# Will this change to a Trainium2 kernel pass its check?

The kernel runs 3 model parts in a row (aimv2, helium, llama1b) on the 8 cores of one Trainium2 chip. It is written with Tile and Bass and kept as a source tree under src/, which a build step joins into one file. The check builds it, runs it in the instruction-level simulator with the race detector on, and compares the outputs with a reference. The source before the change passes.

## The change

~~~diff
--- a/src/common/arena.py
+++ b/src/common/arena.py
@@ -20,12 +20,12 @@
     rows=(0, 1, 2, 3), q=4, k=5, v=6, table=7,
     scores=(0, 1, 2, 3), weights=(4, 7), mix=(5, 6), project=(7, 1, 2, 3),
     gate=(4, 4, 6, 4), up=(5, 5, 7, 5), hidden=(0, 1), down=((6, 7), (2, 3), (2, 3), (2, 3)),
-    fold=(2, 6, 2, 0), out=(2, 3, 0, 3),
+    fold=(2, 6, 2, 0), out=(2, 3, 3, 3),
 )
 HELIUM = SimpleNamespace(
     norm=(1, 0), raw=(6, 6, 4), swapped=(7, 7, 5), scores=((6, 7), (6, 7), (4, 5)), weights=(0, 1), project=(2, 6, 7),
 )
-LLAMA1B = SimpleNamespace(chain=3, qkv=2, past=2, values=2, keys=(2, 3, 4, 5))
+LLAMA1B = SimpleNamespace(chain=3, qkv=2, past=2, values=2, keys=(6, 7, 4, 5))
 class Arena:
     def __init__(self, nc, stack):
         self.nc = nc
--- a/src/helium/loads.py
+++ b/src/helium/loads.py
@@ -13,8 +13,7 @@
     k.stream.load("load_angles", loads)
 def load_front(k, b, after):
     low, high = rows(k, b, 0), rows(k, b, 1)
-    k.stream.load("load_helium", low[:1] + high, after=after)
-    k.stream.load("load_helium_kv", low[1:], queue="scalar", after=after)
+    k.stream.load("load_helium", [low[0], low[1], high[0], low[2], high[1], high[2]], after=after)
 def load_back(k, b, after):
     src = k.ins["helium_w_o"][:, :].rearrange("(k p) c -> p k c", p=P)
     k.stream.load("load_helium_o", pieces(b.wo, b.wo[:], src, 8), after=after)
--- a/src/schedule.py
+++ b/src/schedule.py
@@ -96,23 +96,21 @@
         (turn, a, 3), (rotate, b, 0), (own, a, b, 0), (warm, 4, 3),
         (scores, b, 0, 0), (scores, b, 0, 1), (fold, a, 2), (send_z, a, 2), (warm, 4, 3), (divide, b, 0, 0), (weights, b, 0, 0, dve), (warm, 4, 1),
         (divide, b, 0, 1), (weights, b, 0, 1, dve), (warm, 4, 1), *mix(0),
-        (down, a, 3, dve, act), (send_down, a, 3), (a_up.squares, a, 0, act), (up, a, 0, 0), (a_fold.rows, a, 1),
-        (sq, a, b, 1, dve), (products, a, b, 1, 0), (sums, b, 1), (roots, b, 1), (products, a, b, 1, 1), (rounded, b, 1), (values, b, 1),
-        (a_up.sums, a, 0), (a_up.roots, a, 0),
+        (down, a, 3, dve, act), (send_down, a, 3), (a_up.squares, a, 0, act), (up, a, 0, 0), keys[0], (a_up.sums, a, 0), (a_up.roots, a, 0),
+        (up, a, 0, 1), (a_up.activate, a, 0), keys[1], (a_fold.rows, a, 1), (turn, a, 0), (warm, 3, 1),
         (h_project.run, b, 0), (l_loads.load_front, c, [b.mixR[0]]), (l_loads.load_cache, c, "k", [1], [b.mixR[0]]),
-        (swap, b, 1), (l_enter.pick, b, c), (l_enter.send, c), (table, b, 1), (rotate, b, 1), (own, a, b, 1),
-        (scores, b, 1, 0), (scores, b, 1, 1), keys[0], (fold, a, 3), (send_z, a, 3), keys[1], (up, a, 0, 1), (a_fold.rows, a, 2),
-        (l_enter.gain, c), (l_loads.load_cache, c, "v", [0, 1], [c.xR]), (l_loads.load_back, c, [c.xR]),
-        (divide, b, 1, 0), (divide, b, 1, 1), (l_qkv.products, c, 0), (l_enter.sums, c), (l_enter.roots, c), (a_up.activate, a, 0),
-        (l_qkv.tables, c), (l_qkv.scale_tables, c), (l_qkv.products, c, 1),
-        (l_qkv.rotate, c), (weights, b, 1, 0, act), (weights, b, 1, 1, act), keys[2], keys[3],
-        (l_scores.spread, c), *mix(1), (turn, a, 0), (a_fold.rows, a, 3), (outputs.send_first, a, b), (l_scores.scores, c), (sq, a, b, 2, dve),
+        (sq, a, b, 1, dve), (l_enter.pick, b, c), (l_enter.send, c), (products, a, b, 1, 0), (sums, b, 1), (roots, b, 1), (products, a, b, 1, 1),
+        (rounded, b, 1), (values, b, 1), (fold, a, 3), (send_z, a, 3), (swap, b, 1), (table, b, 1), keys[2], (a_fold.rows, a, 2),
+        (l_enter.gain, c), (l_loads.load_cache, c, "v", [0, 1], [c.xR]), (l_loads.load_back, c, [c.xR]), (rotate, b, 1), (own, a, b, 1),
+        (l_qkv.products, c, 0), (l_enter.sums, c), (l_enter.roots, c), (l_qkv.tables, c), (l_qkv.scale_tables, c), (l_qkv.products, c, 1),
+        (l_qkv.rotate, c), keys[3], (scores, b, 1, 0), (scores, b, 1, 1),
+        (l_scores.spread, c), (a_fold.rows, a, 3), (outputs.send_first, a, b), (warm, 2, 2), (l_scores.scores, c), (sq, a, b, 2, dve),
         (l_scores.exponents, c), (products, a, b, 2, 0), (sums, b, 2), (roots, b, 2), (products, a, b, 2, 1), (l_scores.divide, c), (rounded, b, 2),
         (l_mix.turn, c), (table, b, 2), (swap, b, 2), (values, b, 2),
-        (l_mix.values, c), (rotate, b, 2), (own, a, b, 2), (warm, 6, 2), (l_mix.lift, c), (l_mix.send, c),
-        (scores, b, 2, 0), (scores, b, 2, 1), (down, a, 0, dve, act), (send_down, a, 0), (divide, b, 2, 0), (divide, b, 2, 1),
-        (weights, b, 2, 0, dve), (weights, b, 2, 1, act), *mix(2), (outputs.store_first, a, b), (l_project.run, b, c), (h_project.run, b, 1), (fold, a, 0),
-        (a_fold.rows, a, 0), (warm, 3, 2), (h_project.run, b, 2),
+        (l_mix.values, c), (rotate, b, 2), (own, a, b, 2), (divide, b, 1, 0), (divide, b, 1, 1), (warm, 6, 2), (l_mix.lift, c), (l_mix.send, c),
+        (scores, b, 2, 0), (scores, b, 2, 1), (weights, b, 1, 0, dve), (weights, b, 1, 1, act), *mix(1), (divide, b, 2, 0), (divide, b, 2, 1),
+        (down, a, 0, dve, act), (send_down, a, 0), (weights, b, 2, 0, dve), (weights, b, 2, 1, act), *mix(2), (outputs.store_first, a, b),
+        (l_project.run, b, c), (h_project.run, b, 1), (fold, a, 0), (a_fold.rows, a, 0), (warm, 3, 2), (h_project.run, b, 2),
         (outputs.send_last, a, b, c), (outputs.store_last, a, b, c),
     ]
 
~~~

## Review

The diff changes bank tuples in src/common/arena.py, a load order in src/helium/loads.py and the step list in src/schedule.py. This read opens src/common/arena.py whole: what do the numbers in out, keys, scores and project name, and how does the arena guard a bank that is used again?

~~~text
$ cat -n src/common/arena.py | sed -n '1,80p'
1	from types import SimpleNamespace
2	from src.common.types import BF16, F32, P
3	SLAB = 207 * 1024
4	BANKS = 8
5	K = 1024
6	ENTRY, ENTRY_KEYS, ENTRY_END = 0, 16 * K, 24 * K
7	WEIGHTS1, WEIGHTS1_END = 24 * K, 49 * K
8	WORK1, WORK1_END = 49 * K, 88 * K
9	SOFTMAX1 = WORK1
10	HEADS1 = WORK1 + 8 * K
11	HIDDEN1, HIDDEN1_END = WORK1 + 12 * K, WORK1 + 12 * K + 7040
12	DOWN1 = WORK1_END - 11 * K
13	WEIGHTS2, WEIGHTS2_END = 88 * K, 112 * K
14	TWIN2, TWIN2_END = WEIGHTS2 + 8 * K, WEIGHTS2 + 16 * K
15	WORK2, WORK2_END = 112 * K, 132 * K
16	CONSTS, CONSTS_END = 132 * K, 136 * K
17	RECEIVE, RECEIVE_END = 136 * K, 206 * K
18	assert RECEIVE_END <= SLAB
19	AIMV2 = SimpleNamespace(
20	    rows=(0, 1, 2, 3), q=4, k=5, v=6, table=7,
21	    scores=(0, 1, 2, 3), weights=(4, 7), mix=(5, 6), project=(7, 1, 2, 3),
22	    gate=(4, 4, 6, 4), up=(5, 5, 7, 5), hidden=(0, 1), down=((6, 7), (2, 3), (2, 3), (2, 3)),
23	    fold=(2, 6, 2, 0), out=(2, 3, 0, 3),
24	)
25	HELIUM = SimpleNamespace(
26	    norm=(1, 0), raw=(6, 6, 4), swapped=(7, 7, 5), scores=((6, 7), (6, 7), (4, 5)), weights=(0, 1), project=(2, 6, 7),
27	)
28	LLAMA1B = SimpleNamespace(chain=3, qkv=2, past=2, values=2, keys=(2, 3, 4, 5))
29	class Arena:
30	    def __init__(self, nc, stack):
31	        self.nc = nc
32	        self.slab = stack.enter_context(nc.sbuf_tensor("slab", [P, SLAB // 2], BF16))
33	        self.base = nc.sbuf_base - SLAB
34	        self.bank = [stack.enter_context(nc.psum_tensor(f"bank{i}", [P, 512], F32)) for i in range(BANKS)]
35	        self.used = {}
36	    def place(self, name, shape, dtype, at, end=SLAB):
37	        size = 2 if dtype == BF16 else 4
38	        for n in shape[1:]:
39	            size *= n
40	        assert at % 64 == 0 and at + size <= end, (name, at, size, end)
41	        tensor = self.nc.alloc_sbuf_tensor_at(name, list(shape), dtype, offset=self.base + at)
42	        self.used[name] = (at, at + size)
43	        return tensor, -(-(at + size) // 64) * 64
44	    def lay(self, places, at, end, prefix=""):
45	        out = {}
46	        for name, (shape, dtype) in places.items():
47	            out[name], at = self.place(prefix + name, shape, dtype, at, end)
48	        return out, at
49	def wide(bank):
50	    return bank.bitcast(BF16)
~~~

Numbers index eight PSUM banks (line 34); nothing here guards reuse, and place asserts the alignment and the end (line 40) but no overlap, so SBUF regions such as HIDDEN1, inside WORK1, may overlay others. From the third hunk: what do keys, mix, fold and the step order mean in src/schedule.py?

~~~text
$ cat -n src/schedule.py | sed -n '38,117p'
38	        with exchange.opened(tc, a.received + b.received + c.received, 32) as k.exchange, tc.manual_schedule():
39	            play(k, "enter", enter(k, a, b, c))
40	            play(k, "aimv2", aimv2(k, a, b, c))
41	            play(k, "helium", helium(k, a, b, c))
42	def enter(k, a, b, c):
43	    dve = k.dve
44	    turn, copy, squares = a_norm.turn, a_norm.copy, a_norm.squares
45	    return [
46	        (a_loads.load_entry, a),
47	        (consts.first,), CUT,
48	        (a_loads.load_index,), (a_loads.load_mlp, a), (h_loads.load_angles, b),
49	        (warm, 7, 4), (turn, a, 0), (copy, a, 0, dve), (squares, a, 0), (warm, 7, 3), CUT,
50	        (gains.turn, 7, 1), CUT,
51	        (turn, a, 1), (copy, a, 1, dve), (squares, a, 1), (turn, a, 2), (copy, a, 2, dve), (squares, a, 2),
52	        (turn, a, 3), (copy, a, 3, dve), (squares, a, 3), (warm, 7, 1), (a_norm.roots, a), (l_loads.load_cache, c, "k", [0], []),
53	        (a_loads.load_own, a),
54	        (consts.rest,), (h_weights.constants, b), CUT,
55	    ]
56	def aimv2(k, a, b, c):
57	    act, dve = k.act, k.dve
58	    scores, exponents, weights, copy, mix, send_mix = a_att.scores, a_att.exponents, a_att.weights, a_att.copy, a_att.mix, a_att.send
59	    project, send_x1 = a_project.run, a_project.send
60	    gain = lambda lane, w, tiles: (a_up.gains, a, lane, w, tiles)
61	    scale = lambda lane, half, tiles: (h_weights.scale, b, lane, half, tiles)
62	    sq, up, sums, roots = a_up.squares, a_up.products, a_up.sums, a_up.roots
63	    activate, turn, down, send_down = a_up.activate, a_up.turn, a_down.run, a_down.send
64	    queries, keys, values = a_qkv.copy_queries, a_qkv.copy_keys, a_qkv.copy_values
65	    return [
66	        (a_qkv.gains_qk, a), (a_qkv.gains_v, a), (a_norm.diagonals, a), (a_qkv.products_qk, a),
67	        (a_qkv.products_v, a, range(6)), (queries, a, 1, 1), (keys, a), (queries, a, 2, 2),
68	        (scores, a, 1), (a_qkv.products_v, a, (6, 7)), (scores, a, 2), (scores, a, 3), (exponents, a, 1), (values, a),
69	        (queries, a, 0, 1), (scores, a, 0), (exponents, a, 2),
70	        (warm, 4, 2), (weights, a, 1), (exponents, a, 3), (warm, 5, 2), (copy, a, 1, dve), (mix, a, 1), (send_mix, a, 1),
71	        (weights, a, 2), (warm, 6, 1), (copy, a, 2, act), (exponents, a, 0), (mix, a, 2), (send_mix, a, 2),
72	        (weights, a, 3), (warm, 5, 2), (copy, a, 3, dve), (mix, a, 3), (send_mix, a, 3),
73	        (gains.turn, 4, 2), (weights, a, 0), (warm, 6, 1), (copy, a, 0, act), (warm, 4, 3),
74	        (project, a, 1), (send_x1, a, 1), gain(dve, a.wg, range(3)), (mix, a, 0),
75	        (project, a, 2), (send_x1, a, 2), (send_mix, a, 0), gain(dve, a.wg, range(3, 8)), gain(act, a.wu, range(2)),
76	        (project, a, 3), (send_x1, a, 3), gain(dve, a.wu, range(4, 8)), gain(act, a.wu, range(2, 4)), (warm, 4, 6),
77	        (sq, a, 1, dve), (h_loads.load_front, b, [a.x1R[1]]),
78	        (up, a, 1, 0), (sums, a, 1), (roots, a, 1), (up, a, 1, 1), (activate, a, 1),
79	        (up, a, 2, 0), (sq, a, 2, dve), (turn, a, 1), (h_weights.twice, b), (sums, a, 2), (roots, a, 2), (warm, 2, 1),
80	        (down, a, 1, dve, act), (send_down, a, 1),
81	        (up, a, 2, 1), scale(dve, 0, range(5)), (activate, a, 2), (sq, a, 3, act), (up, a, 3, 0), scale(dve, 0, (5, 6, 7)),
82	        (sums, a, 3), (roots, a, 3), (turn, a, 2), scale(act, 1, (0,)), (project, a, 0), scale(dve, 1, (5, 6, 7)), (warm, 2, 3),
83	        (a_fold.run, a, 1), (a_fold.send, a, 1), (send_x1, a, 0), scale(act, 1, (1, 2, 3)), (down, a, 2, act, act), (send_down, a, 2), scale(act, 1, (4,)),
84	        (h_weights.add_up, b, (0, 1, 2, 3, 5, 6, 7, 4)), (up, a, 3, 1), (h_weights.angles, b, (7, 6)), (activate, a, 3), (warm, 7, 1),
85	    ]
86	def helium(k, a, b, c):
87	    act, dve = k.act, k.dve
88	    scores, divide, weights, keys = h_att.scores, h_att.divide, h_att.weights, l_cache.steps(k, c)
89	    up, turn, down, send_down, fold, send_z = a_up.products, a_up.turn, a_down.run, a_down.send, a_fold.run, a_fold.send
90	    sq, products, sums, roots, rounded = h_norm.squares, h_qkv.products, h_norm.sums, h_norm.roots, h_qkv.rounded
91	    swap, values, table, rotate, own = h_qkv.swap, h_qkv.values, h_norm.table, h_qkv.rotate, h_project.own_columns
92	    mix = lambda t: [(h_att.mix, b, t, 0), (h_att.mix, b, t, 1), (h_att.send, b, t)]
93	    return [
94	        (sq, a, b, 0, act), (h_loads.load_back, b, [a.zR[0]]), (l_loads.load_queries, c, [a.zR[0]]),
95	        (products, a, b, 0, 0), (sums, b, 0), (roots, b, 0), (products, a, b, 0, 1), (rounded, b, 0), (values, b, 0), (swap, b, 0), (table, b, 0),
96	        (turn, a, 3), (rotate, b, 0), (own, a, b, 0), (warm, 4, 3),
97	        (scores, b, 0, 0), (scores, b, 0, 1), (fold, a, 2), (send_z, a, 2), (warm, 4, 3), (divide, b, 0, 0), (weights, b, 0, 0, dve), (warm, 4, 1),
98	        (divide, b, 0, 1), (weights, b, 0, 1, dve), (warm, 4, 1), *mix(0),
99	        (down, a, 3, dve, act), (send_down, a, 3), (a_up.squares, a, 0, act), (up, a, 0, 0), (a_fold.rows, a, 1),
100	        (sq, a, b, 1, dve), (products, a, b, 1, 0), (sums, b, 1), (roots, b, 1), (products, a, b, 1, 1), (rounded, b, 1), (values, b, 1),
101	        (a_up.sums, a, 0), (a_up.roots, a, 0),
102	        (h_project.run, b, 0), (l_loads.load_front, c, [b.mixR[0]]), (l_loads.load_cache, c, "k", [1], [b.mixR[0]]),
103	        (swap, b, 1), (l_enter.pick, b, c), (l_enter.send, c), (table, b, 1), (rotate, b, 1), (own, a, b, 1),
104	        (scores, b, 1, 0), (scores, b, 1, 1), keys[0], (fold, a, 3), (send_z, a, 3), keys[1], (up, a, 0, 1), (a_fold.rows, a, 2),
105	        (l_enter.gain, c), (l_loads.load_cache, c, "v", [0, 1], [c.xR]), (l_loads.load_back, c, [c.xR]),
106	        (divide, b, 1, 0), (divide, b, 1, 1), (l_qkv.products, c, 0), (l_enter.sums, c), (l_enter.roots, c), (a_up.activate, a, 0),
107	        (l_qkv.tables, c), (l_qkv.scale_tables, c), (l_qkv.products, c, 1),
108	        (l_qkv.rotate, c), (weights, b, 1, 0, act), (weights, b, 1, 1, act), keys[2], keys[3],
109	        (l_scores.spread, c), *mix(1), (turn, a, 0), (a_fold.rows, a, 3), (outputs.send_first, a, b), (l_scores.scores, c), (sq, a, b, 2, dve),
110	        (l_scores.exponents, c), (products, a, b, 2, 0), (sums, b, 2), (roots, b, 2), (products, a, b, 2, 1), (l_scores.divide, c), (rounded, b, 2),
111	        (l_mix.turn, c), (table, b, 2), (swap, b, 2), (values, b, 2),
112	        (l_mix.values, c), (rotate, b, 2), (own, a, b, 2), (warm, 6, 2), (l_mix.lift, c), (l_mix.send, c),
113	        (scores, b, 2, 0), (scores, b, 2, 1), (down, a, 0, dve, act), (send_down, a, 0), (divide, b, 2, 0), (divide, b, 2, 1),
114	        (weights, b, 2, 0, dve), (weights, b, 2, 1, act), *mix(2), (outputs.store_first, a, b), (l_project.run, b, c), (h_project.run, b, 1), (fold, a, 0),
115	        (a_fold.rows, a, 0), (warm, 3, 2), (h_project.run, b, 2),
116	        (outputs.send_last, a, b, c), (outputs.store_last, a, b, c),
117	    ]
~~~

Hunk three runs a_up.activate and turn for tile 0 before the Helium chain of tile 1, and divide, weights and mix of tile 1 after values of tile 2. HIDDEN1 (arena.py line 11) and other offsets come from src/common/arena.py. Which files place tiles in those regions, and at which offsets?

~~~text
$ grep -rnE 'HIDDEN1|DOWN1|HEADS1|SOFTMAX1|WORK1|WORK2|TWIN2|WEIGHTS[12]|ENTRY|RECEIVE|CONSTS|\.lay\(|\.place\(' src
src/aimv2/plan.py:5:ENTRY = {
src/aimv2/plan.py:51:RECEIVE = {
src/aimv2/plan.py:62:        self.lay(ENTRY, arena.ENTRY, arena.ENTRY_KEYS)
src/aimv2/plan.py:63:        self.lay(TURNED, arena.ENTRY_KEYS, arena.ENTRY_END)
src/aimv2/plan.py:64:        self.lay(SQUARES, arena.ENTRY_KEYS, arena.ENTRY_END)
src/aimv2/plan.py:65:        self.lay(WEIGHTS, arena.WEIGHTS1, arena.WEIGHTS1_END)
src/aimv2/plan.py:66:        self.lay(SOFTMAX, arena.SOFTMAX1, arena.HEADS1)
src/aimv2/plan.py:67:        self.lay(HEADS, arena.HEADS1, arena.HIDDEN1)
src/aimv2/plan.py:68:        self.lay(ROWS, arena.HIDDEN1, arena.HIDDEN1_END)
src/aimv2/plan.py:69:        self.lay(WORK, arena.HIDDEN1_END, arena.DOWN1)
src/aimv2/plan.py:70:        self.lay(DOWN, arena.DOWN1, arena.WORK1_END)
src/aimv2/plan.py:71:        self.receive_end = self.receive(RECEIVE, arena.RECEIVE, arena.RECEIVE_END)
src/schedule.py:37:        k.gains = gains.Gains(k.arena, k.consts.end, arena.CONSTS_END)
src/common/arena.py:6:ENTRY, ENTRY_KEYS, ENTRY_END = 0, 16 * K, 24 * K
src/common/arena.py:7:WEIGHTS1, WEIGHTS1_END = 24 * K, 49 * K
src/common/arena.py:8:WORK1, WORK1_END = 49 * K, 88 * K
src/common/arena.py:9:SOFTMAX1 = WORK1
src/common/arena.py:10:HEADS1 = WORK1 + 8 * K
src/common/arena.py:11:HIDDEN1, HIDDEN1_END = WORK1 + 12 * K, WORK1 + 12 * K + 7040
src/common/arena.py:12:DOWN1 = WORK1_END - 11 * K
src/common/arena.py:13:WEIGHTS2, WEIGHTS2_END = 88 * K, 112 * K
src/common/arena.py:14:TWIN2, TWIN2_END = WEIGHTS2 + 8 * K, WEIGHTS2 + 16 * K
src/common/arena.py:15:WORK2, WORK2_END = 112 * K, 132 * K
src/common/arena.py:16:CONSTS, CONSTS_END = 132 * K, 136 * K
src/common/arena.py:17:RECEIVE, RECEIVE_END = 136 * K, 206 * K
src/common/arena.py:18:assert RECEIVE_END <= SLAB
src/common/arena.py:47:            out[name], at = self.place(prefix + name, shape, dtype, at, end)
src/common/gains.py:4:ENTRY = "aimv2_g_a"
src/common/gains.py:11:        self.entry, _ = arena_.place("gain_entry", [PARTS, STEP * P], BF16, arena.HIDDEN1, arena.HIDDEN1_END)
src/common/gains.py:12:        self.first, at = arena_.place("gain_rows1", [8, P], BF16, at, end)
src/common/gains.py:13:        self.second, at = arena_.place("gain_rows2", [16, P], BF16, at, end)
src/common/gains.py:14:        self.third, self.end = arena_.place("gain_rows3", [PAIRS, 2 * P], BF16, at, end)
src/common/gains.py:16:    return (k.gains.entry, k.gains.entry[:], k.ins[ENTRY][:].rearrange("(a f) -> a f", a=PARTS))
src/common/consts.py:22:        self.tensors, self.end = arena_.lay(PLACES, arena.CONSTS, arena.CONSTS_END)
src/common/places.py:7:        tensors, at = self.arena.lay(places, at, end, self.prefix)
src/common/places.py:16:        at = self.lay(places, at, end)
src/llama1b/plan.py:41:RECEIVE = {"xR": ([P, CORES, 2, SEQS], BF16), "mixR": ([P, CORES, 2, SEQS], BF16), "yN": ([SEQS, CORES, OUT], BF16)}
src/llama1b/plan.py:46:        self.lay(CACHE, arena.ENTRY, arena.ENTRY_END)
src/llama1b/plan.py:47:        self.lay(FRONT_A, arena.TWIN2, arena.TWIN2_END)
src/llama1b/plan.py:48:        self.lay(SPREAD, self.lay(FRONT_B, arena.WEIGHTS1, arena.WEIGHTS1 + 4 * arena.K), arena.WEIGHTS1 + 6 * arena.K)
(53 lines in all)
~~~

The printed 40 of 53 lines place aimv2 SQUARES and TURNED at ENTRY_KEYS to ENTRY_END (src/aimv2/plan.py lines 63-64) and llama1b CACHE at ENTRY to ENTRY_END (src/llama1b/plan.py line 46), while keys[0] now stands between squares and sums. Which tiles and sizes does CACHE in src/llama1b/plan.py hold, and what lies elsewhere?

~~~text
$ cat -n src/llama1b/plan.py | sed -n '1,60p'
1	from src.common import arena
2	from src.common.places import Places, per
3	from src.common.types import BF16, CORES, F32, P
4	from src.llama1b.config import HEAD, HEADS, KT, OUT, PAIRS, PAST, QUARTERS, ROWS, SEQS, TILES
5	CACHE = {
6	    **per(2, "kc", [P, SEQS // 2, TILES, HEAD], BF16),
7	    "vc": ([P, SEQS, TILES, HEAD], BF16),
8	    "keysT": ([P, PAIRS, PAST], BF16),
9	}
10	FRONT_A = {"wq": ([P, KT, HEADS * HEAD], BF16)}
11	FRONT_B = {"wkv": ([P, CORES, 2, 2, HEAD], BF16)}
12	BACK = {"wo": ([P, KT, OUT], BF16)}
13	EARLY = {
14	    "cosn": ([SEQS, 32], BF16),
15	    "sinn": ([SEQS, 32], BF16),
16	    "xs": ([P, 2, SEQS], BF16),
17	    "ownT": ([SEQS, QUARTERS, P], BF16),
18	    "mixq": ([P, QUARTERS, HEAD], BF16),
19	    "trigr": ([SEQS, 2, 2, 32], F32),
20	}
21	TURN_A = {"turnA": ([SEQS, HEADS + 1, HEAD], F32), "vnew": ([SEQS, HEAD], BF16)}
22	TURN_B = {"turnB": ([SEQS, HEADS + 1, HEAD], F32), "knew": ([P, SEQS], BF16)}
23	TURNED = {"turned": ([SEQS, HEADS + 1, HEAD], BF16)}
24	SPREAD = {
25	    "spread": ([P, PAIRS * (ROWS + 8)], BF16),
26	    "trig": ([SEQS, 2, 2, 32], F32),
27	}
28	TAIL = {
29	    "sq": ([P, KT, SEQS], BF16),
30	    "xg": ([P, KT, SEQS], BF16),
31	    "weights": ([ROWS, PAST + SEQS], BF16),
32	    "weightsT": ([P, TILES, ROWS], BF16),
33	    "mixs": ([P, 2, SEQS], BF16),
34	    "ys": ([SEQS, OUT], BF16),
35	    "mean": ([SEQS, 1], F32),
36	    "r": ([SEQS, 1], F32),
37	    "nmax": ([ROWS, 3], F32),
38	    "rsum": ([ROWS, 3], F32),
39	    "rinv": ([ROWS, 1], F32),
40	}
41	RECEIVE = {"xR": ([P, CORES, 2, SEQS], BF16), "mixR": ([P, CORES, 2, SEQS], BF16), "yN": ([SEQS, CORES, OUT], BF16)}
42	class Plan(Places):
43	    def __init__(self, arena_, work_at, receive_at):
44	        super().__init__(arena_, "l_")
45	        self.at = {}
46	        self.lay(CACHE, arena.ENTRY, arena.ENTRY_END)
47	        self.lay(FRONT_A, arena.TWIN2, arena.TWIN2_END)
48	        self.lay(SPREAD, self.lay(FRONT_B, arena.WEIGHTS1, arena.WEIGHTS1 + 4 * arena.K), arena.WEIGHTS1 + 6 * arena.K)
49	        self.lay(BACK, arena.RECEIVE, arena.RECEIVE + 8 * arena.K)
50	        self.lay(EARLY, work_at, arena.WORK2_END)
51	        rows = arena.HIDDEN1
52	        self.lay(TURN_A, rows, rows + 1408)
53	        self.lay(TURN_B, rows + 2 * 1408, rows + 3 * 1408)
54	        self.lay(TURNED, rows + 4 * 1408, rows + 4 * 1408 + 704)
55	        self.lay(TAIL, self.receive(RECEIVE, receive_at, arena.RECEIVE_END), arena.SLAB)
~~~

Open from the region grep: src/aimv2/plan.py lines 62-71 place the aimv2 tiles. This read asks for the exact shapes behind ENTRY, TURNED, SQUARES, ROWS, WORK and DOWN there, to set their byte ranges against the llama1b CACHE range.

~~~text
$ cat -n src/aimv2/plan.py | sed -n '1,78p'
1	from src.aimv2.config import HIDDEN, KT, PARTS, STEP, TILES, TOKENS
2	from src.common import arena
3	from src.common.places import Places, per
4	from src.common.types import BF16, CORES, F32, P
5	ENTRY = {
6	    **per(TILES, "x", [P, KT * P], BF16),
7	    **per(2, "junk", [P, KT * P], BF16),
8	    "diag": ([P, 2, TILES, P], BF16),
9	    "table": ([P, TOKENS], F32),
10	}
11	TURNED = {"hT": ([P, KT, TOKENS], BF16)}
12	SQUARES = per(TILES, "sq", [P, KT, P], BF16)
13	WEIGHTS = {
14	    **per(PARTS, "w1", [P, 2, STEP, P], BF16),
15	    "w1v": ([P, KT, P], BF16),
16	    "wo": ([P, KT, P], BF16),
17	    "wg": ([P, KT, HIDDEN], BF16),
18	    "wu": ([P, KT, HIDDEN], BF16),
19	    "wd": ([P, 3, KT * P], BF16),
20	}
21	SOFTMAX = {**per(TILES, "P", [P, TOKENS], BF16), **per(TILES, "PT", [P, TILES, P], BF16)}
22	HEADS = {
23	    "qT": ([P, TOKENS], BF16),
24	    "kT": ([P, TOKENS], BF16),
25	    "v": ([P, TILES, P], BF16),
26	}
27	ROWS = {
28	    **per(2, "tanh", [P, HIDDEN], F32),
29	    **per(2, "gate", [P, HIDDEN], F32),
30	    **per(2, "hid", [P, HIDDEN], BF16),
31	}
32	WORK = {
33	    "xs": ([P, TILES, P], BF16),
34	    **per(TILES, "mixs", [P, P], BF16),
35	    **per(TILES, "x1f", [P, P], F32),
36	    **per(TILES, "x1s", [P, P], BF16),
37	    **per(TILES, "ys", [P, P], BF16),
38	    **per(TILES, "yn", [P, P], BF16),
39	    "ssq": ([P, TILES], F32),
40	    "r": ([P, TILES], F32),
41	    "high": ([P, TILES], BF16),
42	    "low": ([P, TILES], F32),
43	    **per(TILES, "nmax", [P, 1], F32),
44	    **per(TILES, "rsum", [P, 1], F32),
45	    **per(TILES, "rinv", [P, 1], F32),
46	    **per(TILES, "mean", [P, 1], F32),
47	    **per(TILES, "rh", [P, 1], F32),
48	    **per(TILES, "c", [P, 1], F32),
49	}
50	DOWN = {**per(TILES, "dns", [P, KT, P], BF16), **per(TILES, "hidT", [P, 3, P], BF16)}
51	RECEIVE = {
52	    **per(TILES, "mixR", [P, CORES, P], BF16),
53	    **per(TILES, "x1R", [P, CORES, P], BF16),
54	    **per(TILES, "dnR", [P, CORES, P], BF16),
55	    **per(TILES - 1, "zR", [P, CORES, P], BF16),
56	    **per(TILES, "yN", [P, CORES, P], BF16),
57	}
58	class Plan(Places):
59	    def __init__(self, arena_):
60	        super().__init__(arena_, "a_")
61	        self.at = {}
62	        self.lay(ENTRY, arena.ENTRY, arena.ENTRY_KEYS)
63	        self.lay(TURNED, arena.ENTRY_KEYS, arena.ENTRY_END)
64	        self.lay(SQUARES, arena.ENTRY_KEYS, arena.ENTRY_END)
65	        self.lay(WEIGHTS, arena.WEIGHTS1, arena.WEIGHTS1_END)
66	        self.lay(SOFTMAX, arena.SOFTMAX1, arena.HEADS1)
67	        self.lay(HEADS, arena.HEADS1, arena.HIDDEN1)
68	        self.lay(ROWS, arena.HIDDEN1, arena.HIDDEN1_END)
69	        self.lay(WORK, arena.HIDDEN1_END, arena.DOWN1)
70	        self.lay(DOWN, arena.DOWN1, arena.WORK1_END)
71	        self.receive_end = self.receive(RECEIVE, arena.RECEIVE, arena.RECEIVE_END)
~~~

CACHE holds two kc tiles, vc and last keysT; SQUARES starts at ENTRY_KEYS with sq0, and ROWS of aimv2 shares HIDDEN1 with llama1b TURN_A, TURN_B and TURNED. Who writes or reads keysT and the kc tiles, and what are SEQS, PAST and PAIRS?

~~~text
$ grep -rnE 'keysT|\.kc|^(SEQS|PAST|PAIRS|HEAD|HEADS|TILES|QUARTERS|KT|HIDDEN)\b.*=|a\.sq\b|a\.sq\[|arena\.LLAMA1B|\.keys\b|def steps' src
src/aimv2/config.py:2:TILES = TOKENS // 128
src/aimv2/config.py:4:KT = WIDTH // 128
src/aimv2/plan.py:22:HEADS = {
src/outputs.py:20:    early = a.mixR + a.x1R + a.dnR + a.zR + a.yN[1:] + b.mixR + b.yN[:1] + [c.xR, c.mixR, *c.kc, c.vc, c.wo, c.wq, c.wkv, b.wo]
src/llama1b/config.py:1:SEQS, WIDTH, HEAD, HEADS, PAST = 16, 2048, 64, 4, 512
src/llama1b/config.py:2:KT = 16
src/llama1b/config.py:3:TILES = PAST // 128
src/llama1b/config.py:4:PAIRS = SEQS // 2
src/llama1b/config.py:5:QUARTERS = 4
src/llama1b/plan.py:8:    "keysT": ([P, PAIRS, PAST], BF16),
src/llama1b/cache.py:4:BANKS = LLAMA1B.keys
src/llama1b/cache.py:6:    nc, bank, half = k.nc, k.bank[number], c.kc[first // (PAIRS // 2)]
src/llama1b/cache.py:17:    dst = c.keysT[:, first : first + 2, :].rearrange("p j (t c) -> p j t c", t=TILES)
src/llama1b/cache.py:19:    lane.over(bank, c.keysT)
src/llama1b/cache.py:20:def steps(k, c):
src/llama1b/scores.py:39:        inst = nc.tensor.matmul(past[0:ROWS, :], c.spread[:, j * ROWS : (j + 1) * ROWS], c.keysT[:, j, :], **one)
src/llama1b/scores.py:44:    pe.over(c.spread, c.knew, c.keysT, past, new)
src/llama1b/loads.py:7:    both = [(c.kc[i], c.kc[i][:], src[:, i * n : (i + 1) * n]) for i in range(2)] if which == "k" else pieces(c.vc, c.vc[:], src, n)
src/helium/config.py:2:TILES = TOKENS // 128
src/helium/config.py:3:KT = 8
~~~

With SEQS 16, TILES 4, HEAD 64, each kc is 8*4*64*2 = 4096 bytes and vc 16*4*64*2 = 8192, so keysT begins at 2*4096 + 8192 = 16384, ENTRY_KEYS. From l_cache.steps (src/schedule.py line 88): which pairs of keysT does keys[0] write, and on which bank and wait?

~~~text
$ cat -n src/llama1b/cache.py | sed -n '1,40p'
1	from src.common.arena import LLAMA1B, wide
2	from src.common.types import P
3	from src.llama1b.config import HEAD, PAIRS, SEQS, TILES
4	BANKS = LLAMA1B.keys
5	def turn(k, c, first, number, lane, copy):
6	    nc, bank, half = k.nc, k.bank[number], c.kc[first // (PAIRS // 2)]
7	    k.take(k.pe, number)
8	    out = wide(bank)[:].rearrange("p (j t c) -> p j t c", j=2, t=TILES)
9	    for j in range(2):
10	        for t in range(TILES):
11	            for s in range(2):
12	                keys = half[:, (2 * (first + j) + s) % (SEQS // 2), t, :]
13	                inst = nc.tensor.transpose(out[s * HEAD : (s + 1) * HEAD, j, t, :], keys, k.consts.ident[:])
14	    n = k.pe.add(inst)
15	    k.pe.over(half)
16	    lane.wait(n)
17	    dst = c.keysT[:, first : first + 2, :].rearrange("p j (t c) -> p j t c", t=TILES)
18	    c.at["keys", first] = k.give(lane.add(copy(dst, out)), number)
19	    lane.over(bank, c.keysT)
20	def steps(k, c):
21	    act, dve = (k.act, k.nc.scalar.copy), (k.dve, k.nc.vector.tensor_copy)
22	    return [(turn, c, 2 * i, BANKS[i], *(act, dve)[i % 2]) for i in range(4)]
~~~

From (a_up.squares, a, 0, act) and (a_up.sums, a, 0) in the third hunk: in src/aimv2/mlp_up.py, the file the name a_up likely stands for, what does squares write and what does sums read on the tensor engine, and from which tile?

~~~text
$ cat -n src/aimv2/mlp_up.py | sed -n '1,75p'
1	from src.aimv2.config import EPS, GAIN_M, HID, HIDDEN, KT, STAT, turn_of
2	from src.common import matmul, norms
3	from src.common.arena import AIMV2, wide
4	from src.common.types import ACT, ALU, P
5	GATE, UP, TURN = AIMV2.gate, AIMV2.up, AIMV2.hidden
6	def gains(k, p, lane, w, tiles):
7	    for i in tiles:
8	        g = k.consts.gains1[:, GAIN_M + i : GAIN_M + i + 1]
9	        if lane is k.act:
10	            n = lane.add(k.nc.scalar.activation(w[:, i, :], w[:, i, :], ACT.Copy, scale=g))
11	        else:
12	            n = lane.add(lane.engine.tensor_scalar(w[:, i, :], w[:, i, :], g, None, ALU.mult))
13	        p.at["gained", id(w), i] = n
14	    lane.over(w)
15	def squares(k, p, t, lane):
16	    p.at["squared", t] = norms.square(k, lane, p.sq[t][:], p.x1R[t][:])
17	    lane.over(p.x1R[t], p.sq[t])
18	def products(k, p, t, part):
19	    nc, i = k.nc, turn_of(t) % 2
20	    gate, up = k.bank[GATE[t]], k.bank[UP[t]]
21	    if part == 0:
22	        k.take(k.pe, GATE[t], UP[t])
23	    for j in range(part * KT // 2, (part + 1) * KT // 2):
24	        one = dict(start=j == 0, stop=j == KT - 1)
25	        k.pe.wait(p.at.get(("gained", id(p.wg), j)), p.at.get(("gained", id(p.wu), j)))
26	        nc.tensor.matmul(gate[:, 0:HIDDEN], p.x1R[t][:, j, :], p.wg[:, j, :], **one)
27	        inst = nc.tensor.matmul(up[:, 0:HIDDEN], p.x1R[t][:, j, :], p.wu[:, j, :], **one)
28	    p.at["multiplied", t] = k.pe.add(inst)
29	    k.pe.over(p.x1R[t], p.wg, p.wu, gate, up)
30	def sums(k, p, t):
31	    p.at["summed", t] = norms.sums(k, TURN[turn_of(t) % 2], p.sq[t], STAT, p.at["squared", t])
32	def roots(k, p, t):
33	    n = norms.root(k, TURN[turn_of(t) % 2], p.mean[t], p.rh[t], 4 * EPS, p.at["summed", t])
34	    p.at["rooted", t] = n
35	    k.dve.wait(n)
36	    p.at["halved", t] = k.dve.add(k.nc.vector.scalar_tensor_tensor(p.c[t][:], p.rh[t][:], 2.0, p.rh[t][:], ALU.mult, ALU.mult))
37	    k.dve.over(p.rh[t], p.c[t])
38	def activate(k, p, t):
39	    nc, i = k.nc, turn_of(t) % 2
40	    gate, up = k.bank[GATE[t]], k.bank[UP[t]]
41	    k.take(k.act, ("tanh", i))
42	    k.act.wait(p.at["multiplied", t], p.at["rooted", t])
43	    n = k.act.add(nc.scalar.activation(p.tanh[i][:], gate[:, 0:HIDDEN], ACT.Tanh, scale=p.rh[t][:]))
44	    k.act.over(p.rh[t])
45	    k.take(k.dve, ("gate", i), ("hid", i))
46	    k.dve.wait(n)
47	    n = k.dve.add(nc.vector.scalar_tensor_tensor(p.gate[i][:], p.tanh[i][:], 1.0, gate[:, 0:HIDDEN], ALU.add, ALU.mult))
48	    k.give(n, GATE[t], ("tanh", i))
49	    k.dve.over(gate, p.tanh[i])
50	    k.dve.wait(n, p.at["halved", t])
51	    n = k.dve.add(nc.vector.scalar_tensor_tensor(p.hid[i][:], up[:, 0:HIDDEN], p.c[t][:], p.gate[i][:], ALU.mult, ALU.mult))
52	    p.at["hidden", t] = k.give(n, UP[t], ("gate", i))
53	    k.dve.over(up, p.gate[i], p.c[t], p.hid[i])
54	def turn(k, p, t):
55	    nc, i = k.nc, turn_of(t) % 2
56	    bank = k.bank[TURN[i]]
57	    out = wide(bank)[:, 0 : 3 * P].rearrange("p (j c) -> p j c", j=3)
58	    k.take(k.pe, TURN[i])
59	    k.pe.wait(p.at["hidden", t])
60	    n = k.pe.add(matmul.turn_blocks(nc, out, p.hid[i], k.consts.ident, HID))
61	    k.give(n, ("hid", i))
62	    k.pe.over(p.hid[i])
63	    k.act.wait(n)
64	    k.act.add(nc.scalar.copy(p.hidT[t][:, 0:2, :], out[:, 0:2, :]))
65	    p.at["turned", t] = k.give(k.act.add(nc.scalar.copy(p.hidT[t][0:96, 2, :], out[0:96, 2, :])), TURN[i])
66	    k.act.over(bank, p.hidT[t])
~~~

Here keys[0] writes keysT pairs 0 and 1, 2*512*2 = 2048 bytes from ENTRY_KEYS, where SQUARES begins with sq0; cache.py line 16 waits for the transposes only, while mlp_up.py line 31 passes just squared. Where are over, take, give, norms.sums and add defined?

~~~text
$ grep -rnE 'def (over|take|give|wait|add|sums|square|root|turn_of|per|receive|lay|play)\b|tile_release|release|free\(|alloc_sbuf_tensor_at|^KT|^TILES|WIDTH.*=|manual_schedule' src
src/aimv2/config.py:1:TOKENS, WIDTH, HEAD, HIDDEN = 512, 1024, 128, 352
src/aimv2/config.py:2:TILES = TOKENS // 128
src/aimv2/config.py:4:KT = WIDTH // 128
src/aimv2/config.py:11:def turn_of(t):
src/aimv2/mlp_up.py:30:def sums(k, p, t):
src/schedule.py:38:        with exchange.opened(tc, a.received + b.received + c.received, 32) as k.exchange, tc.manual_schedule():
src/common/arena.py:41:        tensor = self.nc.alloc_sbuf_tensor_at(name, list(shape), dtype, offset=self.base + at)
src/common/arena.py:44:    def lay(self, places, at, end, prefix=""):
src/common/core.py:15:    def take(self, lane, *names):
src/common/core.py:24:    def give(self, mark, *names):
src/common/lanes.py:20:    def add(self, inst):
src/common/lanes.py:24:    def wait(self, *marks):
src/common/lanes.py:31:    def over(self, *tensors):
src/common/places.py:1:def per(n, name, shape, dtype):
src/common/places.py:6:    def lay(self, places, at, end):
src/common/places.py:14:    def receive(self, places, at, end):
src/common/play.py:3:def play(k, name, steps):
src/common/norms.py:14:def square(k, lane, sq, x):
src/common/norms.py:18:def sums(k, number, sq, stat, squared):
src/common/norms.py:25:def root(k, number, mean, r, eps, summed):
src/llama1b/config.py:1:SEQS, WIDTH, HEAD, HEADS, PAST = 16, 2048, 64, 4, 512
src/llama1b/config.py:2:KT = 16
src/llama1b/config.py:3:TILES = PAST // 128
src/llama1b/enter.py:28:def sums(k, c):
src/helium/norm.py:11:def sums(k, b, t):
src/helium/config.py:2:TILES = TOKENS // 128
src/helium/config.py:3:KT = 8
~~~

KT is 1024 // 128 = 8 in aimv2, so sq0 is 8*128*2 = 2048 bytes, exactly the range of keysT pairs 0 and 1. The grep named src/common/lanes.py lines 20-31 for add, wait and over. Does over place any wait between an overlaying write and an older tile's reader?

~~~text
$ cat -n src/common/lanes.py | sed -n '1,60p'
1	from contextlib import contextmanager
2	from dataclasses import dataclass
3	@dataclass(frozen=True)
4	class Mark:
5	    lane: "Lane"
6	    section: int
7	    n: int
8	def flat(marks):
9	    for m in marks:
10	        if isinstance(m, tuple):
11	            yield from flat(m)
12	        elif m is not None:
13	            yield m
14	class Lane:
15	    def __init__(self, tc, engine, name):
16	        self.engine, self.sem = engine, tc.alloc_semaphore(name)
17	        self.n, self.section, self.done = 0, 0, None
18	    def begin(self, section, done):
19	        self.n, self.section, self.done = 0, section, done
20	    def add(self, inst):
21	        inst.then_inc(self.sem, 1)
22	        self.n += 1
23	        return Mark(self, self.section, self.n)
24	    def wait(self, *marks):
25	        last = {}
26	        for m in flat(marks):
27	            if m.section == self.section and m.n > last.get(m.lane.sem.num, m).n - 1:
28	                last[m.lane.sem.num] = m
29	        for m in last.values():
30	            self.engine.wait_ge(m.lane.sem, m.n)
31	    def over(self, *tensors):
32	        self.done.setdefault((self.sem, self.n), []).extend(t[:] for t in tensors)
33	class Lanes:
34	    def __init__(self, tc):
35	        nc = tc.nc
36	        self.tc, self.sections = tc, 0
37	        self.touched = {}
38	        self.pe = Lane(tc, nc.tensor, "pe")
39	        self.act = Lane(tc, nc.scalar, "act")
40	        self.dve = Lane(tc, nc.vector, "dve")
41	        self.pool = Lane(tc, nc.gpsimd, "pool")
42	        self.all = (self.pe, self.act, self.dve, self.pool)
43	    @contextmanager
44	    def section(self, name):
45	        self.sections += 1
46	        self.touched.clear()
47	        done = {}
48	        for lane in self.all:
49	            lane.begin(self.sections, done)
50	        with self.tc.tile_critical(name=name, done=done):
51	            yield
52	            for lane in self.all:
53	                if lane.n:
54	                    lane.over(*self.touched.values())
~~~

The same grep named src/common/norms.py lines 14-25 for square, sums and root. On which engine does sums read sq, after which wait and bank take, and does anything there order it against a write of keysT?

~~~text
$ cat -n src/common/norms.py | sed -n '1,45p'
1	from src.common import matmul
2	from src.common.types import ACT, ALU
3	def square_rows(nc, junk, ssq, x, width):
4	    return nc.scalar.activation(junk, x, ACT.Square, scale=width**-0.5, accum_out=ssq)
5	def square_rows_with_eps(nc, junk, mean, x, width, eps):
6	    return nc.vector.tensor_tensor_reduce(junk, x, x, 1.0 / width, eps, ALU.mult, ALU.add, mean)
7	def add_eps(engine, out, mean, eps):
8	    return engine.tensor_scalar(out, mean, eps, None, ALU.add)
9	def inverse_root(k, r, shifted):
10	    exponent = k.consts.exponent[0 : r.shape[0], 0 : r.shape[1]]
11	    return k.nc.gpsimd.tensor_tensor(r, shifted, exponent, ALU.pow)
12	def scale_rows(nc, engine, out, x, r):
13	    return engine.tensor_scalar(out, x, r, None, ALU.mult)
14	def square(k, lane, sq, x):
15	    if lane is k.act:
16	        return lane.add(k.nc.scalar.activation(sq, x, ACT.Square))
17	    return lane.add(k.nc.vector.tensor_tensor(sq, x, x, ALU.mult))
18	def sums(k, number, sq, stat, squared):
19	    bank, column, rows = k.bank[number], k.consts.stat[:, stat : stat + 1], sq.shape[2]
20	    k.take(k.pe, number)
21	    k.pe.wait(squared)
22	    n = k.pe.add(matmul.accumulate(k.nc, bank[0:rows, 0:1], [(sq[:, j, :], column) for j in range(sq.shape[1])]))
23	    k.pe.over(sq, bank)
24	    return n
25	def root(k, number, mean, r, eps, summed):
26	    bank, rows = k.bank[number], mean.shape[0]
27	    k.dve.wait(summed)
28	    n = k.give(k.dve.add(add_eps(k.nc.vector, mean[:], bank[0:rows, 0:1], eps)), number)
29	    k.dve.over(bank)
30	    k.pool.wait(n)
31	    n = k.pool.add(inverse_root(k, r[:], mean[:]))
32	    k.pool.over(mean, r)
33	    return n
~~~

Neither over nor sums places a wait on keysT: over records tensors under the lane's semaphore and count (line 32), sums waits for squared and take alone. The earlier grep named src/common/core.py lines 15-24 for take and give. Which marks does take wait for, and could that wait cover the keysT copy before sq0 is read, or reject a held bank?

~~~text
$ cat -n src/common/core.py | sed -n '1,45p'
1	from src.common.arena import Arena
2	from src.common.consts import Consts
3	from src.common.lanes import Lanes
4	from src.common.stream import Stream
5	class Core(Lanes):
6	    def __init__(self, tc, ins, outs, stack):
7	        super().__init__(tc)
8	        self.nc, self.ins, self.outs = tc.nc, ins, outs
9	        self.arena = Arena(tc.nc, stack)
10	        self.bank = self.arena.bank
11	        self.consts = Consts(self.arena, self.touched)
12	        self.stream = Stream(tc)
13	        self.exchange = None
14	        self.held, self.busy = {}, set()
15	    def take(self, lane, *names):
16	        self.wait_for(lane, *names)
17	        for name in names:
18	            if isinstance(name, int):
19	                assert name not in self.busy, f"bank {name} is still in use"
20	                self.busy.add(name)
21	    def wait_for(self, lane, *names):
22	        assert not self.busy & set(names), f"of banks {names} one is still in use"
23	        lane.wait(*(self.held.get(name) for name in names))
24	    def give(self, mark, *names):
25	        for name in names:
26	            self.held[name] = mark
27	            self.busy.discard(name)
28	        return mark
~~~

core.py lines 15-27 answer it: take waits for the held mark of the named bank if that mark is of the current section (src/common/lanes.py line 27). keys[0] gives its copy mark to bank 6, while sums of tile 0 takes bank 0 or 1 (arena.py line 22), so that mark is not awaited. Open: busy assertions for other moved banks, such as warm 6, and Helium tile placement. Does the check report unordered access to sq0 and keysT?

## Verdict

1. The change moves keys[0] from after a_up.sums of tile 0 to between squares and sums, and its bank from 2 to 6.
2. Bytes: in src/llama1b/plan.py lines 5-9, keysT follows two kc tiles and vc, at 2*4096 + 8192 = 16384, which is ENTRY_KEYS. src/aimv2/plan.py line 64 lays sq0 there, 8*128*2 = 2048 bytes. keys[0] writes pairs 0 and 1, 2*512*2 = 2048 bytes: the same range.
3. Before: the tensor engine issued sums of tile 0 (norms.py line 22 reads sq0), then the transposes of keys[0]; the ACT copy waited for those transposes (cache.py line 16), hence for the read.
4. Now: the transposes come first and the ACT copy waits for them alone. The later sums waits for squared, and for the held mark of bank 0 or 1 if that mark is of the same section (norms.py lines 20-21, core.py lines 21-23, lanes.py line 27). The copy's mark lies under bank 6 and under c.at, so neither wait reaches it; lanes.py lines 31-32 add none. The write of keysT and the read of sq0 are unordered. This hazard likely fires and weighs most.
5. Closed: aimv2 hid and llama1b turned share HIDDEN1, but turn of tile 0, which followed the l_qkv steps before, now precedes them in the list; likely safe.
6. Open: busy-bank assertions (core.py lines 19 and 22) for warm 6 after divide, Helium softmax and value tiles of token groups 1 and 2, the one-queue load order, and the out banks. These were not read and weigh less.

Forecast: data race.

## The check

~~~text
tile_stack_aimv2_helium_llama1b.py: 45 modules, 1637 lines
E   concourse.bass_interp.WorkerRaceCondition: Worker process crashed during simulation: 1 (exit code 1), 2 (exit code 1), 3 (exit code 1), 4 (exit code 1), 5 (exit code 1), 6 (exit code 1), 7 (exit code 1), 8 (exit code 1)
E   Worker 1 raised bass_rust.RaceCondition: Single-core race (core 0)
E   WRITE(timed_kernel/l_keysT_297) without proper synchronization with prior op READ(timed_kernel/a_sq0_116) which is PE instruction #450, but this WRITE is only synchronized with PE instructions through #449.
E   Prior Instruction I-1508 :  PE Matmult wait:S[dve]>=118 out=[dt.float32@bank1_set:[[512, 128], [1, 1]]] in=[dt.bfloat16@timed_kernel/stat_101_set:[[4, 128], [1, 1]], dt.bfloat16@timed_kernel/a_sq0_116_set:[[1024, 128], [1, 128]]] start_tensor_calc=True stop_tensor_calc=False tile_size=(128, 128) tile_position=(0, 0)  layer=timed_kernel
E   Current Instruction I-1506 : ACT TensorCopy wait:S[pe]>=89 out=[dt.bfloat16@timed_kernel/l_keysT_297_set:[[4096, 128], [1, 1024]]] in=[dt.bfloat16@bank6_set:[[1024, 128], [1, 1024]]]  update:S[act]++1 layer=timed_kernel
E   Prior READ AP: PhysicalAccessPattern(ap=[[1024, 128], [1, 128]], offset=0, dtype=dt.bfloat16, dynamic_ap_info=None, memref='timed_kernel/a_sq0_116', memsetref='timed_kernel/a_sq0_116_set', shape_register=None, bass_ap=None)
E   Current WRITE AP: PhysicalAccessPattern(ap=[[4096, 128], [1, 1024]], offset=0, dtype=dt.bfloat16, dynamic_ap_info=None, memref='timed_kernel/l_keysT_297', memsetref='timed_kernel/l_keysT_297_set', shape_register=None, bass_ap=None)
E   Shadow view of prior READ:213
E   Shadow view of current WRITE:746
E   Prior Instruction Traceback:
E     File "test_sim_stack_aimv2_helium_llama1b.py", line 1161, in test_tile_stack_aimv2_helium_llama1b
E       _rtest()
E     File "test_sim_stack_aimv2_helium_llama1b.py", line 867, in test_tile_stack_aimv2_helium_llama1b
E       _ret = tile_stack_aimv2_helium_llama1b_kernel(tc, ins, outs)
E     File "src/main.py:14, in tile_stack_aimv2_helium_llama1b_kernel
E       schedule__run(tc, ins, outs)
E     File "src/schedule.py:41, in schedule__run
E       common_play__play(k, "helium", schedule__helium(k, a, b, c))
E     File "src/common/play.py:17, in common_play__play
E       flush()
E     File "src/common/play.py:10, in flush
E       fn(k, *args)
E     File "src/aimv2/mlp_up.py:31, in aimv2_mlp_up__sums
E       p.at["summed", t] = common_norms__sums(k, aimv2_mlp_up__TURN[aimv2_config__turn_of(t) % 2], p.sq[t], aimv2_config__STAT, p.at["squared", t])
E     File "src/common/norms.py:22, in common_norms__sums
E       n = k.pe.add(common_matmul__accumulate(k.nc, bank[0:rows, 0:1], [(sq[:, j, :], column) for j in range(sq.shape[1])]))
E     File "src/common/matmul.py:6, in common_matmul__accumulate
E       inst = nc.tensor.matmul(out, lhsT, rhs, start=start and i == 0, stop=stop and i == len(pairs) - 1)
E   Current Instruction Traceback:
E     File "test_sim_stack_aimv2_helium_llama1b.py", line 1161, in test_tile_stack_aimv2_helium_llama1b
E       _rtest()
E     File "test_sim_stack_aimv2_helium_llama1b.py", line 867, in test_tile_stack_aimv2_helium_llama1b
E       _ret = tile_stack_aimv2_helium_llama1b_kernel(tc, ins, outs)
E     File "src/main.py:14, in tile_stack_aimv2_helium_llama1b_kernel
E       schedule__run(tc, ins, outs)
E     File "src/schedule.py:41, in schedule__run
E       common_play__play(k, "helium", schedule__helium(k, a, b, c))
E     File "src/common/play.py:17, in common_play__play
E       flush()
E     File "src/common/play.py:10, in flush
...
E     File "src/llama1b/cache.py:18, in llama1b_cache__turn
E       c.at["keys", first] = k.give(lane.add(copy(dst, out)), number)
E   caused by RuntimeError: in instruction I-1506: OpDebugInfo(OpDebugInfoData { op_name: None, tensorizer_id: None, filename: Some("tile_stack_aimv2_helium_llama1b.py"), lineno: Some(1208), bass_funcname: Some("llama1b_cache__turn"), kernel_name: Some("test_tile_stack_aimv2_helium_llama1b:timed_kernel"), 
E   (The other workers' errors are in this exception's `raised`, and on stderr.)
1 failed
~~~

## Finding the cause

The run printed a race: the ACT write of keysT waits for pe 89 and is synchronized with PE through #449, while the PE read of a_sq0 is #450 in sums, on bank 1. Before keys[0] is moved behind that read: which Helium tiles lie in the entry, work or twin regions and could collide with keys[0] in its new place?

~~~text
$ grep -rnE 'arena\.[A-Z0-9_]+|": \(\[|per\(' src/helium
src/helium/plan.py:6:    "wqkv": ([P, KT, COLUMNS], BF16),
src/helium/plan.py:7:    "wtwin": ([P, KT, COLUMNS], BF16),
src/helium/plan.py:8:    "wo": ([P, OUT_KT, OUT], BF16),
src/helium/plan.py:11:    "cosn": ([P, TILES, 64], BF16),
src/helium/plan.py:12:    "sinn": ([P, TILES, 64], BF16),
src/helium/plan.py:13:    "twice": ([P, 2, TILES, 64, 2], BF16),
src/helium/plan.py:14:    "angles": ([P, 2, TILES * P], BF16),
src/helium/plan.py:15:    "onesf": ([P, P], F32),
src/helium/plan.py:16:    "qkT": ([P, HEADS + 1, TILES * P], BF16),
src/helium/plan.py:17:    "v": ([P, TILES, P], BF16),
src/helium/plan.py:18:    **per(TILES, "zown", [P, 2, P], BF16),
src/helium/plan.py:19:    **per(TILES, "diag", [P, P], F32),
src/helium/plan.py:20:    **per(2, "qkb", [P, 3 * P], BF16),
src/helium/plan.py:21:    **per(TILES, "mixs", [P, HEADS, P], BF16),
src/helium/plan.py:22:    **per(TILES, "ys", [P, OUT], BF16),
src/helium/plan.py:23:    **per(TILES, "mean", [P, 1], F32),
src/helium/plan.py:24:    **per(TILES, "r", [P, 1], F32),
src/helium/plan.py:25:    **per(TILES, "rq", [P, 1], F32),
src/helium/plan.py:26:    **per(TILES * HEADS, "shift", [P, 1], F32),
src/helium/plan.py:27:    **per(TILES * HEADS, "nmax", [P, 1], F32),
src/helium/plan.py:28:    **per(TILES * HEADS, "rsum", [P, 1], F32),
src/helium/plan.py:29:    **per(TILES * HEADS, "rinv", [P, 1], F32),
src/helium/plan.py:31:SOFTMAX = {**per(3, "P", [P, TILES * P], BF16), **per(3, "PT", [P, TILES, P], BF16)}
src/helium/plan.py:32:SQUARES = per(2, "sq", [P, KT, P], BF16)
src/helium/plan.py:33:ROTARY = {"turnA": ([P, 3, P], F32), "turnB": ([P, 3, P], F32)}
src/helium/plan.py:34:KEYS = {"turnK": ([P, P], F32)}
src/helium/plan.py:36:    **per(TILES, "mixR", [P, CORES, HEADS, P], BF16),
src/helium/plan.py:37:    **per(TILES, "yN", [P, CORES, OUT], BF16),
src/helium/plan.py:41:        super().__init__(arena_, "h_")
src/helium/plan.py:43:        self.lay(WEIGHTS, arena.WEIGHTS2, arena.WEIGHTS2_END)
src/helium/plan.py:44:        self.work_end = self.lay({**WORK, **KEYS}, arena.WORK2, arena.WORK2_END)
src/helium/plan.py:45:        self.lay(ROTARY, self.lay(SOFTMAX, arena.SOFTMAX1, arena.HEADS1), arena.HEADS1)
src/helium/plan.py:46:        self.lay(SQUARES, arena.HEADS1, arena.HIDDEN1)
src/helium/plan.py:47:        self.receive_end = self.receive(RECEIVE, receive_at, arena.RECEIVE_END)
~~~

The Helium lines answer it: SQUARES goes to HEADS1, SOFTMAX and ROTARY to SOFTMAX1, WEIGHTS and WORK to WEIGHTS2 and WORK2, so none of the listed Helium tiles is laid at ENTRY_KEYS. This patch puts keys[0] behind sums and roots of tile 0. Does the check then pass, or does another of the moved steps show a fault?

The race detector names the ACT write of l_keysT by keys[0] (src/llama1b/cache.py line 18) against the PE read of a_sq0 in a_up.sums of tile 0 (mlp_up.py line 31, norms.py line 22). Both tiles begin at ENTRY_KEYS, and pairs 0 and 1 of keysT cover the 2048 bytes of sq0. The diff line that reads up, keys[0], sums, roots set it off: the PE queue now holds the transposes of keys[0] before the matmuls of sums. The ACT copy waits for pe 89, the transposes, and is synchronized with PE through #449; the reported read is #450, the first matmul of sums, and no wait covers it. Before the change keys[0] followed sums, so the wait for its transposes covered the read too.

~~~diff
--- a/src/schedule.py
+++ b/src/schedule.py
@@ -96,7 +96,7 @@
         (turn, a, 3), (rotate, b, 0), (own, a, b, 0), (warm, 4, 3),
         (scores, b, 0, 0), (scores, b, 0, 1), (fold, a, 2), (send_z, a, 2), (warm, 4, 3), (divide, b, 0, 0), (weights, b, 0, 0, dve), (warm, 4, 1),
         (divide, b, 0, 1), (weights, b, 0, 1, dve), (warm, 4, 1), *mix(0),
-        (down, a, 3, dve, act), (send_down, a, 3), (a_up.squares, a, 0, act), (up, a, 0, 0), keys[0], (a_up.sums, a, 0), (a_up.roots, a, 0),
+        (down, a, 3, dve, act), (send_down, a, 3), (a_up.squares, a, 0, act), (up, a, 0, 0), (a_up.sums, a, 0), (a_up.roots, a, 0), keys[0],
         (up, a, 0, 1), (a_up.activate, a, 0), keys[1], (a_fold.rows, a, 1), (turn, a, 0), (warm, 3, 1),
         (h_project.run, b, 0), (l_loads.load_front, c, [b.mixR[0]]), (l_loads.load_cache, c, "k", [1], [b.mixR[0]]),
         (sq, a, b, 1, dve), (l_enter.pick, b, c), (l_enter.send, c), (products, a, b, 1, 0), (sums, b, 1), (roots, b, 1), (products, a, b, 1, 1),
~~~

The check likely passes: sums then stands ahead of the transposes of keys[0] on the PE queue, so the wait of the ACT copy covers the read of sq0. Bank 6 stays with keys[0]. The other moved steps remain partly unread, and a second fault there is possible but less likely.

~~~text
tile_stack_aimv2_helium_llama1b.py: 45 modules, 1637 lines
E   concourse.bass_interp.WorkerRaceCondition: Worker process crashed during simulation: 1 (exit code 1), 2 (exit code 1), 3 (exit code 1), 4 (exit code 1), 5 (exit code 1), 6 (exit code 1), 7 (exit code 1), 8 (exit code 1)
E   Worker 1 raised bass_rust.RaceCondition: Single-core race (core 0)
E   WRITE(timed_kernel/h_P2_280) without proper synchronization with prior op READ(timed_kernel/h_P2_280) which is PE instruction #801, but this WRITE is only synchronized with PE instructions through #800.
E   Prior Instruction I-2762 :  PE Matmult wait:S[dve]>=168 out=[dt.bfloat16@bank0_set:[[1024, 128], [1, 128]]] in=[dt.bfloat16@timed_kernel/ident_94_set:[[128, 128], [1, 128]], dt.bfloat16@timed_kernel/h_P2_280_set:[[384, 128], [1, 128]]] start_tensor_calc=True stop_tensor_calc=True is_transpose=True tile_size=(128, 128) tile_position=(0, 0)  layer=timed_kernel
E   Current Instruction I-2761 : ACT Activation wait:S[pe]>=127 out=[dt.bfloat16@timed_kernel/h_P2_280_set:[[384, 128], [1, 384]], dt.float32@timed_kernel/h_rsum5_270_set:[[1, 128], [1, 1]]] in=[dt.float32@bank5_set:[[512, 128], [1, 384]], dt.float32@timed_kernel/h_shift5_258_set:[[1, 128], [1, 1]], dt.float32@timed_kernel/h_rq2_252_set:[[1, 128], [1, 1]], 0] func=ActivationFunctionType.Exp  update:S[act]++1 layer=timed_kernel
E   Prior READ AP: PhysicalAccessPattern(ap=[[384, 128], [1, 128]], offset=0, dtype=dt.bfloat16, dynamic_ap_info=None, memref='timed_kernel/h_P2_280', memsetref='timed_kernel/h_P2_280_set', shape_register=None, bass_ap=None)
E   Current WRITE AP: PhysicalAccessPattern(ap=[[384, 128], [1, 384]], offset=0, dtype=dt.bfloat16, dynamic_ap_info=None, memref='timed_kernel/h_P2_280', memsetref='timed_kernel/h_P2_280_set', shape_register=None, bass_ap=None)
E   Shadow view of prior READ:278
E   Shadow view of current WRITE:1374
E   Prior Instruction Traceback:
E     File "test_sim_stack_aimv2_helium_llama1b.py", line 1161, in test_tile_stack_aimv2_helium_llama1b
E       _rtest()
E     File "test_sim_stack_aimv2_helium_llama1b.py", line 867, in test_tile_stack_aimv2_helium_llama1b
E       _ret = tile_stack_aimv2_helium_llama1b_kernel(tc, ins, outs)
E     File "src/main.py:14, in tile_stack_aimv2_helium_llama1b_kernel
E       schedule__run(tc, ins, outs)
E     File "src/schedule.py:41, in schedule__run
E       common_play__play(k, "helium", schedule__helium(k, a, b, c))
E     File "src/common/play.py:17, in common_play__play
E       flush()
E     File "src/common/play.py:10, in flush
E       fn(k, *args)
E     File "src/helium/attention.py:24, in helium_attention__weights
E       n = common_attention__turn(k, number, keys, b.P[s], b.at.get(("divided", i)))
E     File "src/common/attention.py:30, in common_attention__turn
E       n = k.pe.add(common_matmul__turn_blocks(k.nc, common_attention__turned(bank, keys), weights, k.consts.ident, common_matmul__even_blocks(keys // common_types__P)))
E     File "src/common/matmul.py:12, in common_matmul__turn_blocks
E       inst = nc.tensor.transpose(out[0:w, j, :], src[:, first : first + w], ident[0:rows, 0:rows])
E   Current Instruction Traceback:
E     File "test_sim_stack_aimv2_helium_llama1b.py", line 1161, in test_tile_stack_aimv2_helium_llama1b
E       _rtest()
E     File "test_sim_stack_aimv2_helium_llama1b.py", line 867, in test_tile_stack_aimv2_helium_llama1b
E       _ret = tile_stack_aimv2_helium_llama1b_kernel(tc, ins, outs)
E     File "src/main.py:14, in tile_stack_aimv2_helium_llama1b_kernel
E       schedule__run(tc, ins, outs)
E     File "src/schedule.py:41, in schedule__run
E       common_play__play(k, "helium", schedule__helium(k, a, b, c))
E     File "src/common/play.py:17, in common_play__play
E       flush()
E     File "src/common/play.py:10, in flush
...
E     File "src/common/softmax.py:5, in common_softmax__exponents
E       return nc.scalar.activation(out, scores, common_types__ACT.Exp, bias=negated, scale=scale, accum_out=total)
E   caused by RuntimeError: in instruction I-2761: OpDebugInfo(OpDebugInfoData { op_name: None, tensorizer_id: None, filename: Some("tile_stack_aimv2_helium_llama1b.py"), lineno: Some(318), bass_funcname: Some("common_softmax__exponents"), kernel_name: Some("test_tile_stack_aimv2_helium_llama1b:timed_kernel"), 
E   (The other workers' errors are in this exception's `raised`, and on stderr.)
1 failed
~~~

The keysT race is no longer printed, but a second race is: an ACT Exp write of h_P2, rsum5, against a later PE transpose that reads h_P2 in weights. The file src/helium/attention.py is named. How does it choose the slot s of P and PT, and which waits guard exponents, divide, weights and mix?

~~~text
$ cat -n src/helium/attention.py | sed -n '1,75p'
1	from src.common import attention
2	from src.common.arena import HELIUM
3	from src.common.types import P
4	from src.helium.config import HEADS
5	def slot(t, h):
6	    return (t * HEADS + h) % 3
7	def scores(k, b, t, h):
8	    nc, number, i, keys = k.nc, HELIUM.scores[t][h], t * HEADS + h, (t + 1) * P
9	    bank = k.bank[number]
10	    k.take(k.pe, number)
11	    k.pe.wait(b.at["rotated", t])
12	    nc.tensor.matmul(bank[:, 0:keys], b.qkT[:, h, t * P : keys], b.qkT[:, HEADS, 0:keys], start=True, stop=False)
13	    n = k.pe.add(nc.tensor.matmul(bank[:, t * P : keys], k.consts.ident[:], k.consts.causal[:], start=False, stop=True))
14	    k.pe.over(b.qkT)
15	    k.take(k.act, ("P", slot(t, h)))
16	    scale = (b.rq[t], b.at["scale", t], b.shift[i])
17	    b.at["powered", i] = attention.exponents(k, number, keys, b.nmax[i], b.P[slot(t, h)], b.rsum[i], n, scale)
18	    k.act.over(b.rq[t])
19	def divide(k, b, t, h):
20	    i = t * HEADS + h
21	    b.at["divided", i] = attention.divide(k, (t + 1) * P, b.P[slot(t, h)], b.rsum[i], b.rinv[i], b.at["powered", i])
22	def weights(k, b, t, h, lane):
23	    number, i, keys, s = HELIUM.weights[h], t * HEADS + h, (t + 1) * P, slot(t, h)
24	    n = attention.turn(k, number, keys, b.P[s], b.at.get(("divided", i)))
25	    k.give(n, ("P", s))
26	    k.take(lane, ("PT", s))
27	    b.at["copied", i] = attention.copy(k, number, keys, b.PT[s], n, lane)
28	def mix(k, b, t, h):
29	    number, i, s = HELIUM.scores[t][h], t * HEADS + h, slot(t, h)
30	    bank = k.bank[number]
31	    n = attention.mix(k, number, (t + 1) * P, b.v, b.PT[s], b.at["copied", i], b.at["scaled", t])
32	    k.give(n, ("PT", s))
33	    k.act.wait(n)
34	    k.give(k.act.add(k.nc.scalar.copy(b.mixs[t][:, h, :], bank[:, 0:P])), number)
35	    k.act.over(bank, b.mixs[t])
36	def send(k, b, t):
37	    k.exchange.gather(b.mixR[t][:], b.mixs[t][:], "R p h c -> S p R h c")
~~~

Still on h_P2: src/common/attention.py line 30 is the turn that weights calls in the traceback. Which takes and gives surround the bank and the source tile there?

~~~text
$ cat -n src/common/attention.py | sed -n '1,60p'
1	from src.common import matmul, softmax
2	from src.common.arena import wide
3	from src.common.types import ALU, P
4	def exponents(k, number, keys, nmax, weights, total, scored, scale=None):
5	    nc, bank = k.nc, k.bank[number]
6	    k.dve.wait(scored)
7	    n = k.dve.add(softmax.negated_max(nc, nmax[:], bank[:, 0:keys]))
8	    factor, shift = 1.0, nmax
9	    if scale:
10	        factors, ready, shift = scale
11	        k.dve.wait(n, ready)
12	        n = k.dve.add(nc.vector.tensor_scalar(shift[:], nmax[:], factors[:], None, ALU.mult))
13	        k.dve.over(nmax, factors)
14	        factor = factors[:]
15	    k.act.wait(n)
16	    n = k.act.add(softmax.exponents(nc, weights[:, 0:keys], bank[:, 0:keys], shift[:], total[:], factor))
17	    k.act.over(bank, shift, weights, total)
18	    return k.give(n, number)
19	def turned(bank, keys):
20	    return wide(bank)[:, 0:keys].rearrange("p (j c) -> p j c", c=P)
21	def divide(k, keys, weights, total, inverse, powered):
22	    k.dve.wait(powered)
23	    n = softmax.divide(k, weights[:, 0:keys], total[:], inverse[:])
24	    k.dve.over(weights, total, inverse)
25	    return n
26	def turn(k, number, keys, weights, divided):
27	    bank = k.bank[number]
28	    k.take(k.pe, number)
29	    k.pe.wait(divided)
30	    n = k.pe.add(matmul.turn_blocks(k.nc, turned(bank, keys), weights, k.consts.ident, matmul.even_blocks(keys // P)))
31	    k.pe.over(weights, bank)
32	    return n
33	def copy(k, number, keys, out, ready, lane):
34	    bank = k.bank[number]
35	    lane.wait(ready)
36	    src, dst = turned(bank, keys), out[:, 0 : keys // P, :]
37	    inst = k.nc.scalar.copy(dst, src) if lane is k.act else k.nc.vector.tensor_copy(dst, src)
38	    n = k.give(lane.add(inst), number)
39	    lane.over(bank, out)
40	    return n
41	def mix(k, number, keys, values, weights, *ready):
42	    k.take(k.pe, number)
43	    k.pe.wait(*ready)
44	    pairs = [(values[:, j, :], weights[:, j, :]) for j in range(keys // P)]
45	    n = k.pe.add(matmul.accumulate(k.nc, k.bank[number][:, 0:P], pairs))
46	    k.pe.over(weights, values, k.bank[number])
47	    return n
~~~

The lines answer it: slot is (t * 2 + h) % 3 with two heads, as rsum5 for tile 2 shows, so heads (1,0) and (2,1) share P2; the take before exponents waits for the last given mark if it is of the same section, and weights gives only after its transposes. This patch puts weights (1,0) and (1,1) around scores (2,1). Does the check pass then?

The message names the ACT Exp write of h_P2 with rsum5, that is scores of tile 2, head 1, against the PE transpose in weights that reads h_P2 (src/helium/attention.py line 24). By lines 5-6 slot(1,0) = 2 % 3 = 2 and slot(2,1) = 5 % 3 = 2, so both use P2. The take of ("P", 2) at line 15 waits for the mark last given at line 25 by weights if it is of the same section (src/common/lanes.py line 27). The diff puts (scores, b, 2, 1) before (weights, b, 1, 0, dve), so the mark of weights (1,0) does not exist yet, and exponents may overwrite P2 before its transposes read it. The unchanged list had weights of tile 1 before scores of tile 2.

~~~diff
--- a/src/schedule.py
+++ b/src/schedule.py
@@ -108,7 +108,7 @@
         (l_scores.exponents, c), (products, a, b, 2, 0), (sums, b, 2), (roots, b, 2), (products, a, b, 2, 1), (l_scores.divide, c), (rounded, b, 2),
         (l_mix.turn, c), (table, b, 2), (swap, b, 2), (values, b, 2),
         (l_mix.values, c), (rotate, b, 2), (own, a, b, 2), (divide, b, 1, 0), (divide, b, 1, 1), (warm, 6, 2), (l_mix.lift, c), (l_mix.send, c),
-        (scores, b, 2, 0), (scores, b, 2, 1), (weights, b, 1, 0, dve), (weights, b, 1, 1, act), *mix(1), (divide, b, 2, 0), (divide, b, 2, 1),
+        (scores, b, 2, 0), (weights, b, 1, 0, dve), (scores, b, 2, 1), (weights, b, 1, 1, act), *mix(1), (divide, b, 2, 0), (divide, b, 2, 1),
         (down, a, 0, dve, act), (send_down, a, 0), (weights, b, 2, 0, dve), (weights, b, 2, 1, act), *mix(2), (outputs.store_first, a, b),
         (l_project.run, b, c), (h_project.run, b, 1), (fold, a, 0), (a_fold.rows, a, 0), (warm, 3, 2), (h_project.run, b, 2),
         (outputs.send_last, a, b, c), (outputs.store_last, a, b, c),
~~~

The check likely passes: the take of P slot 2 by scores (2,1) then waits for the transposes of weights (1,0), and P0 of weights (1,1) is not touched by tile 2, whose slots are 1 and 2. A third fault in the moved loads or out banks is possible but less likely.

~~~text
tile_stack_aimv2_helium_llama1b.py: 45 modules, 1637 lines
Relative error of output 0 in the simulator: 3.684e-03
Relative error of output 1 in the simulator: 6.046e-03
Relative error of output 2 in the simulator: 7.651e-03
1 passed
~~~

The fix was run again with one part left out at a time (lines of the changed kernel):
- src/schedule.py:99: needed; without it: E   concourse.bass_interp.WorkerRaceCondition: Worker process crashed during simulation: 1 (exit code 1), 2 (exit code 1), 3 (exit code 1), 4 (exit code 1), 5 (exit code 1), 6 (exit code 1), 7 (exit c
- src/schedule.py:111: needed; without it: E   concourse.bass_interp.WorkerRaceCondition: Worker process crashed during simulation: 1 (exit code 1), 2 (exit code 1), 3 (exit code 1), 4 (exit code 1), 5 (exit code 1), 6 (exit code 1), 7 (exit c

## Why

The change opened two data races through the step list in src/schedule.py. keysT pairs 0 and 1 and sq0 share bytes at ENTRY_KEYS. With keys[0] ahead of a_up.sums of tile 0, the ACT copy into keysT was synchronized with PE through #449, while the read of sq0 was #450; the first run reported that pair. With scores (2,1) ahead of weights (1,0), the take of P slot 2 came before those weights had given their mark, and the second run reported the Exp write of P2 against their transpose. With both reorders the check passed; leaving out either brought a race error back.

The verdict held, but the first patch mended keysT alone and its forecast held a second fault less likely: heads (1,0) and (2,1) share P2.

For both pairs, listing the PE read before the step that overwrites its bytes held, and the reverse order raced.

Read before the verdict: src/common/arena.py:1-80, src/schedule.py:38-117, src/llama1b/plan.py:1-60, src/aimv2/plan.py:1-78, src/llama1b/cache.py:1-40, src/aimv2/mlp_up.py:1-75, src/common/lanes.py:1-60, src/common/norms.py:1-45, src/common/core.py:1-45.
